# Will this change to a Trainium2 kernel pass its check?

The kernel runs 3 model parts in a row (w2v, aftf, olmo1) on the 8 cores of one Trainium2 chip. It is written with Tile and Bass and kept as a source tree under src/, which a build step joins into one file. The check builds it, runs it in the instruction-level simulator with the race detector on, and compares the outputs with a reference. The source before the change passes.

## The change

~~~diff
--- a/src/aftf/load.py
+++ b/src/aftf/load.py
@@ -3,17 +3,19 @@
 def vectors(K):
     nc, i, s = K.nc, K.ins, K.A["vec2_b"]
     for name, c, n in (("g_a", GA, 8), ("b_a", BA, 8), ("b_q", BQ, 1), ("b_k", BK, 1), ("b_v", BV, 1), ("g_m", GM, 8), ("b_m", BM, 8)):
-        nc.scalar.dma_start(out=s[:, c : c + n], in_=i["aftf_" + name][:].rearrange("(p k) -> p k", k=n))
-    nc.scalar.dma_start(out=s[:, BUP : BUP + 4], in_=i["aftf_b_mup"][:].rearrange("(j p) -> p j", p=128), allow_slow_non_contiguous=True)
-    nc.gpsimd.tensor_copy(K.A["vec2"][:, 0:39], s[:, 0:39])
-    nc.scalar.dma_start(out=K.A["bkrow"][:, :], in_=i["aftf_b_k"][:].unsqueeze(0))
+        nc.sync.dma_start(out=s[:, c : c + n], in_=i["aftf_" + name][:].rearrange("(p k) -> p k", k=n))
+    nc.sync.dma_start(out=s[:, BUP : BUP + 4], in_=i["aftf_b_mup"][:].rearrange("(j p) -> p j", p=128), allow_slow_non_contiguous=True)
+    nc.sync.dma_start(out=K.A["bkrow"][:, :], in_=i["aftf_b_k"][:].unsqueeze(0))
+def cast(K):
+    K.nc.gpsimd.tensor_copy(K.A["vec2"][:, 0:39], K.A["vec2_b"][:, 0:39])
 def biases(K):
     nc, i = K.nc, K.ins
-    nc.scalar.dma_start(out=K.A["bo2"][:, :], in_=i["aftf_b_o"][:].unsqueeze(0).broadcast_to([64, 1024]))
-    nc.scalar.dma_start(out=K.A["bd2"][:, :], in_=i["aftf_b_mdown"][:].unsqueeze(0).broadcast_to([64, 1024]))
+    nc.sync.dma_start(out=K.A["bo2"][:, :], in_=i["aftf_b_o"][:].unsqueeze(0).broadcast_to([64, 1024]))
+    nc.sync.dma_start(out=K.A["bd2"][:, :], in_=i["aftf_b_mdown"][:].unsqueeze(0).broadcast_to([64, 1024]))
+def positions(K):
+    return [blocked(K, "pos", "aftf_pos")]
 def early(K):
     return [
-        blocked(K, "pos", "aftf_pos"),
         *(folded(K, f"w{n}2", "aftf_w_" + n) for n in "kvq"),
         folded(K, "wup2", "aftf_w_mup"),
         blocked(K, "wdn2", "aftf_w_mdown"),
--- a/src/aftf/mix.py
+++ b/src/aftf/mix.py
@@ -1,4 +1,5 @@
 from src.aftf.config import BQ, BV
+from src.aftf.near import columns
 from src.common.section import section
 from src.common.types import ACTF, ALU, AX
 def project(K, s, bank, w, bias_row=None):
@@ -21,8 +22,7 @@
     nc = K.nc
     s.pe.wait(ready)
     for r in range(4):
-        cols = slice(128 * r, 512)
-        step = nc.tensor.matmul(K.A.bank(bank)[:, cols], lhsT=src[:, r, :], rhs=K.A["nearT"][:, r, cols], start=r == 0, stop=r == 3, skip_group_check=True)
+        step = nc.tensor.matmul(K.A.bank(bank)[:, 128 * r : 512], lhsT=src[:, r, :], rhs=K.A["nearT"][:, columns(r)], start=r == 0, stop=r == 3, skip_group_check=True)
     return s.pe.tick(step)
 def run(K):
     nc, a = K.nc, K.A
--- a/src/aftf/near.py
+++ b/src/aftf/near.py
@@ -1,5 +1,8 @@
 from src.common.section import section
 from src.common.types import ACTF, ALU, AX
+def columns(r):
+    start = (0, 512, 896, 1152)[r]
+    return slice(start, start + 512 - 128 * r)
 def run(K):
     nc, a = K.nc, K.A
     pos, nearT, m = a["pos"], a["nearT"], a["negmax"]
@@ -18,7 +21,7 @@
             for t in range(r, 4):
                 step = nc.tensor.transpose(ps[:, 128 * t : 128 * t + 128], pos[:, t, 128 * r : 128 * r + 128], a["ident"][:, :])
             s.dve.wait(s.pe.tick(step))
-            emptied.append(s.dve.tick(nc.vector.tensor_copy(nearT[:, r, 128 * r : 512], ps[:, 128 * r : 512])))
+            emptied.append(s.dve.tick(nc.vector.tensor_copy(nearT[:, columns(r)], ps[:, 128 * r : 512])))
         s.last(s.pe, pos, a["ident"])
         s.last(s.act, m)
         s.last(s.dve, nearT, a.pair[2])
--- a/src/aftf/plan.py
+++ b/src/aftf/plan.py
@@ -2,7 +2,7 @@
 KB = 1024
 PLAN = {
     "pos": (42 * KB, (128, 4, 512), BF16, 0, 9),
-    "nearT": (16 * KB, (128, 4, 512), BF16, 6, 10),
+    "nearT": (156 * KB + 256, (128, 1280), BF16, 0, 10),
     "wq2": (22 * KB, (128, 8, 128), BF16, 0, 10),
     "wk2": (24 * KB, (128, 8, 128), BF16, 0, 10),
     "wv2": (20 * KB, (128, 8, 128), BF16, 0, 10),
@@ -10,7 +10,7 @@
     "wdn2": (34 * KB, (128, 4, 1024), BF16, 0, 14),
     "wo2": (70 * KB, (128, 8, 1024), BF16, 8, 12),
     "x1_s": (123 * KB + 512, (128, 8, 64), BF16, 8, 10),
-    "x1_d": (135 * KB, (128, 8, 512), BF16, 0, 10),
+    "x1_d": (135 * KB, (128, 8, 512), BF16, 7, 10),
     "heT": (62 * KB, (128, 512), BF16, 10, 10),
     "hvT": (63 * KB, (128, 512), BF16, 10, 10),
     "sig": (64 * KB, (128, 512), BF16, 10, 10),
@@ -30,9 +30,9 @@
     "bo2": (199 * KB, (64, 1024), BF16, 5, 8),
     "bd2": (201 * KB, (64, 1024), BF16, 5, 15),
     "vec2": (197 * KB + 160, (128, 40), F32, 0, 15),
-    "vec2_b": (198 * KB, (128, 40), BF16, 0, 5),
+    "vec2_b": (198 * KB, (128, 40), BF16, 0, 7),
     "stg2": (197 * KB + 512, (128, 3, 16), F32, 4, 15),
-    "negmax": (198 * KB + 512, (128, 8), F32, 5, 10),
+    "negmax": (198 * KB + 512, (128, 8), F32, 0, 10),
     "bkrow": (198 * KB + 128, (1, 128), BF16, 0, 10),
 }
 
--- a/src/common/arena.py
+++ b/src/common/arena.py
@@ -17,7 +17,7 @@
         check(plan)
         base = nc.lookup_mloc(slab).addr
         self.t = {n: nc.alloc_sbuf_tensor_at(n, list(s), t, offset=base + o) for n, (o, s, t, _, _) in plan.items()}
-        for name, shape in (("y0_root", [1280, 1024]), ("y1_root", [512, 1024]), ("y2_root", [256, 2048])):
+        for name, shape in (("y0_root", [1280, 1024]), ("y1_root", [512, 1024]), ("y2_root0", [128, 2048]), ("y2_root1", [128, 2048])):
             self.t[name] = nc.dram_tensor(name, shape, BF16)
         self.pair = [nc.alloc_psum_tensor(f"pair{i}", [128, 2, 512], F32) for i in range(PAIRS)]
     def __getitem__(self, name):
--- a/src/common/project.py
+++ b/src/common/project.py
@@ -1,16 +1,22 @@
 from src.common import norms
 from src.common.section import section
 from src.common.types import ALU
-def run(K, p):
-    nc, a = K.nc, K.A
-    mix, w, x, z, T = a[p.mix], a[p.w], a[p.x], a[p.z], p.T
-    sc = a[p.scratch][0:T, p.row, :]
+def matmuls(K, p):
+    nc, a, T = K.nc, K.A, p.T
+    mix, w = a[p.mix], a[p.w]
     with section(K, "project_" + p.x) as s:
         for half in range(2):
+            for r in range(8):
+                cols = slice(512 * half, 512 * half + 512)
+                mm = nc.tensor.matmul(a.bank(p.bank + half)[0:T, :], lhsT=mix[:, r, :], rhs=w[:, r, cols], start=r == 0, stop=r == 7)
+            s.pe.tick(mm)
+        s.last(s.pe, mix, w, a.pair[p.bank // 2])
+def norm(K, p):
+    nc, a, T = K.nc, K.A, p.T
+    x, z, sc = a[p.x], a[p.z], a[p.scratch][0:T, p.row, :]
+    with section(K, "norm_" + p.x) as s:
+        for half in range(2):
             ps, cols = a.bank(p.bank + half), slice(512 * half, 512 * half + 512)
-            for r in range(8):
-                mm = nc.tensor.matmul(ps[0:T, :], lhsT=mix[:, r, :], rhs=w[:, r, cols], start=r == 0, stop=r == 7)
-            s.dve.wait(s.pe.tick(mm))
             s.dve.wait(s.dve.tick(nc.vector.tensor_tensor(out=x[:, cols], in0=x[:, cols], in1=ps[0:T, :], op=ALU.add)))
             ready = s.dve.tick(nc.vector.bn_stats(out=sc[:, 2 + 6 * half : 8 + 6 * half], in_=x[:, cols]))
         ready = norms.rstd(s, nc, sc, p.eps, a["power"][0:T, 0:1], norms.mean_var(s, nc, sc, ready))
@@ -18,7 +24,6 @@
         ready = s.dve.tick(norms.normalize(nc, z[0:T, :], x[:, :], sc))
         s.pool.wait(ready)
         s.pool.tick(nc.gpsimd.tensor_tensor(out=x[:, :], in0=x[:, :], in1=a[p.after][0:T, :], op=ALU.add))
-        s.last(s.pe, mix, w)
         s.last(s.dve, z, a.pair[p.bank // 2])
         s.last(s.pool, x, a[p.scratch], a["power"], a[p.after])
 def columns(K, p):
--- a/src/common/stores.py
+++ b/src/common/stores.py
@@ -5,8 +5,8 @@
         return [(rows(dst, first, step, 32 * rank, 32), src[32 * h : 32 * h + 32, :]) for h, (first, step) in enumerate(stripes)]
     exchange.to_root(K, dst, parts)
 def send_columns(K, dst, src):
-    exchange.to_root(K, dst, lambda rank: [(dst[:, 256 * rank : 256 * rank + 256].rearrange("(i p) n -> p i n", i=2), src[:, :, :])])
-def store(K, out, src):
+    exchange.to_root(K, dst, lambda rank: [(dst[:, 256 * rank : 256 * rank + 256], src[:, :])])
+def store(K, out, src, row=0):
     with K.tc.If(K.rank == 0):
-        K.nc.sync.dma_start(out=K.outs[out][:, :], in_=src[:, :])
+        K.nc.sync.dma_start(out=K.outs[out][row : row + src.shape[0], :], in_=src[:, :])
 
--- a/src/olmo1/down.py
+++ b/src/olmo1/down.py
@@ -5,23 +5,19 @@
     nc.gpsimd.memset(f[:, :], 0.0)
     nc.gpsimd.affine_select(out=f[:, :], in_=f[:, :], pattern=[[-1, 224]], compare_op=ALU.not_equal, fill=1.0, base=96, channel_multiplier=1)
     nc.gpsimd.tensor_copy(b[:, :], f[:, :])
-def run(K):
+def run(K, i):
     nc, a = K.nc, K.A
-    sel, res, y, dn = a["sel"], a["res3"], a["y3"], [a[f"dn{q}"] for q in range(4)]
-    with section(K, "down_olmo1") as s:
-        hid = [a[f"hid3_d{q}"] for q in range(4)]
-        out = [a.bank(4 + 2 * i)[:, 0:256] for i in range(2)]
-        for i in range(2):
-            for r in range(4):
-                nc.tensor.matmul(out[i], lhsT=sel[:, 96 - 32 * r : 224 - 32 * r], rhs=res[:, 4 * i + r, :], start=r == 0, stop=False)
+    sel, res, y, out = a["sel"], a["res3"], a[f"y3_{i}"], a.bank(4 + 2 * i)[:, 0:256]
+    with section(K, f"down_olmo1_{i}") as s:
+        for r in range(4):
+            nc.tensor.matmul(out, lhsT=sel[:, 96 - 32 * r : 224 - 32 * r], rhs=res[:, 4 * i + r, :], start=r == 0, stop=False)
         for j in range(8):
-            for i in range(2):
-                for r in range(8):
-                    c = 256 * (j % 2) + 128 * i
-                    step = nc.tensor.matmul(out[i], lhsT=hid[j // 2][:, r, c : c + 128], rhs=dn[j // 2][:, r, j % 2, :], start=False, stop=j == 7 and r == 7)
-                if j == 7:
-                    s.dve.wait(s.pe.tick(step))
-                    s.dve.tick(nc.vector.tensor_copy(y[:, i, :], out[i]))
-        s.last(s.pe, *hid, sel, res, *dn)
-        s.last(s.dve, y, a.pair[2], a.pair[3])
+            hid, dn, c = a[f"hid3_d{j // 2}"], a[f"dn{j // 2}"], 256 * (j % 2) + 128 * i
+            for r in range(8):
+                step = nc.tensor.matmul(out, lhsT=hid[:, r, c : c + 128], rhs=dn[:, r, j % 2, :], start=False, stop=j == 7 and r == 7)
+            s.last(s.pe, hid, dn)
+        s.dve.wait(s.pe.tick(step))
+        s.dve.tick(nc.vector.tensor_copy(y[:, :], out))
+        s.last(s.pe, sel, res)
+        s.last(s.dve, y, a.pair[2 + i])
 
--- a/src/olmo1/load.py
+++ b/src/olmo1/load.py
@@ -1,7 +1,8 @@
 def vectors(K):
     nc, s = K.nc, K.A["vec3_b"]
-    nc.scalar.dma_start(out=s[:, :].rearrange("p (h k) -> p h k", h=2), in_=K.ins["olmo1_g_m"][:].rearrange("(h p k) -> p h k", h=2, k=8))
-    nc.gpsimd.tensor_copy(K.A["vec3"][:, :], s[:, :])
+    nc.sync.dma_start(out=s[:, :].rearrange("p (h k) -> p h k", h=2), in_=K.ins["olmo1_g_m"][:].rearrange("(h p k) -> p h k", h=2, k=8))
+def cast(K):
+    K.nc.gpsimd.tensor_copy(K.A["vec3"][:, :], K.A["vec3_b"][:, :])
 def gate_up(K, q):
     c, loads = slice(256 * q, 256 * q + 256), []
     for w, src in (("gate", "w_gate"), ("upw", "w_up")):
--- a/src/olmo1/plan.py
+++ b/src/olmo1/plan.py
@@ -3,8 +3,8 @@
 GATE_AT = (0, 46, 86, 70)
 DOWN_AT = (26, 34, 181, 143)
 PLAN = {
-    **{f"gate{i}": (GATE_AT[i] * KB, (128, 2, 8, 256), BF16, (8, 9, 12, 13)[i], 16) for i in range(4)},
-    **{f"upw{i}": (GATE_AT[i] * KB + 8 * KB, (128, 2, 8, 256), BF16, (8, 9, 12, 13)[i], 16) for i in range(4)},
+    **{f"gate{i}": (GATE_AT[i] * KB, (128, 2, 8, 256), BF16, (2, 2, 12, 13)[i], 16) for i in range(4)},
+    **{f"upw{i}": (GATE_AT[i] * KB + 8 * KB, (128, 2, 8, 256), BF16, (2, 2, 12, 13)[i], 16) for i in range(4)},
     **{f"dn{i}": (DOWN_AT[i] * KB, (128, 8, 2, 256), BF16, (15, 15, 14, 14)[i], 17) for i in range(4)},
     "z3_s": (67 * KB, (128, 16, 32), BF16, 15, 16),
     "z3_d": (135 * KB, (128, 8, 512), BF16, 11, 16),
@@ -15,7 +15,7 @@
     **{f"hid3_d{q}": ((102 + 8 * q) * KB, (128, 8, 512), BF16, 16, 17) for q in range(4)},
     "sg0": (178 * KB, (128, 256), F32, 16, 16),
     "sg1": (179 * KB, (128, 256), F32, 16, 16),
-    "y3": (177 * KB, (128, 2, 256), BF16, 17, 17),
+    **{f"y3_{i}": (177 * KB + 512 * i, (128, 256), BF16, 17, 17) for i in range(2)},
     "y2c": (16 * KB, (32, 8, 256), BF16, 15, 17),
     "vec3": (197 * KB + 320, (128, 16), F32, 0, 15),
     "vec3_b": (197 * KB + 384, (128, 16), BF16, 0, 5),
--- a/src/schedule.py
+++ b/src/schedule.py
@@ -22,94 +22,104 @@
             stages(K)
 def stages(K):
     a, load_ = K.A, K.stream.issue
-    A, B, (C, D) = GROUP["A"], GROUP["B"], aftf_groups.STRIPES
+    A, B, (C, D), P = GROUP["A"], GROUP["B"], aftf_groups.STRIPES, aftf_groups.PROJECT
     load_(K, "first", load.first(K))
     load.vectors(K)
     load.biases(K)
+    load_(K, "heads", aftf_load.positions(K) + load.heads(K))
     consts.make(K)
-    with exchange.round_of(K, 9, "h0_d0", "h0_d1", "mixA_d", "mixB_d", "hA_d", "hB_d", "pA_d0", "pA_d1", "x1_d"):
+    with exchange.round_of(K, 7, "h0_d0", "h0_d1", "mixA_d", "mixB_d", "hA_d", "pA_d0", "pA_d1"):
         w2v_enter.run(K, 0)
-        load.cast(K)
+        load.cast(K, 0, 16)
         for b in range(2):
             project.columns(K, w2v_enter.COLUMNS[b])
             gather_rows(K, f"h0_d{b}", f"h0_s{b}")
             if b == 0:
                 w2v_enter.run(K, 1)
+        load.cast(K, 16, 39)
         load.residual(K)
+        near.run(K)
         qkv.run(K, 0)
         qkv.run(K, 1, load.second(K) + aftf_load.early(K))
+        aftf_load.vectors(K)
+        olmo1_load.vectors(K)
+        aftf_load.biases(K)
         both = attend.Attend(K, (w2v.A, w2v.B))
         attend.steps(K, both, 12)
         scatter(K, "mixA_d", "mixA_s")
-        aftf_load.vectors(K)
-        olmo1_load.vectors(K)
-        aftf_load.biases(K)
-        attend.steps(K, both, 3)
-        project.run(K, A)
-        attend.steps(K, both, 2)
+        attend.steps(K, both, 4)
+        project.matmuls(K, A)
+        project.norm(K, A)
         project.columns(K, A)
         gather_rows(K, "hA_d", "hA_s")
-        attend.steps(K, both, 4)
-        mlp.run(K, A, range(4))
+        attend.steps(K, both, 5)
+        mlp.run(K, A, range(4), loads=olmo1_load.gate_up(K, 0) + olmo1_load.gate_up(K, 1))
         mlp.run(K, A, downs=range(4), beside=both)
         scatter(K, "pA_d0", "pA_s0")
         mlp.run(K, A, downs=range(4, 8))
         scatter(K, "pA_d1", "pA_s1")
         scatter(K, "mixB_d", "mixB_s")
-        near.run(K)
+        aftf_load.cast(K)
+        olmo1_load.cast(K)
+    with exchange.round_of(K, 5, "x1_d", "hB_d", "mix2_d", "h2_d0", "h2_d1"):
         finish.run(K, A)
         enter.run(K, a["yA"])
-        load_(K, "olmo1_0", olmo1_load.gate_up(K, 0))
-        project.run(K, B)
+        project.matmuls(K, B)
         project.columns(K, aftf_groups.ENTER)
         gather_rows(K, "x1_d", "x1_s")
+        project.norm(K, B)
         project.columns(K, B)
         gather_rows(K, "hB_d", "hB_s")
         load_(K, "aftf_late", aftf_load.late(K))
-    mix.run(K)
-    mlp.run(K, B, range(4), loads=olmo1_load.gate_up(K, 1))
-    with exchange.round_of(K, 11, "y0_root", "mix2_d", "h2_d0", "h2_d1", "p2_0_d0", "p2_0_d1", "p2_1_d0", "p2_1_d1", "pB_d0", "pB_d1", "z3_d"):
+        mix.run(K)
         scatter(K, "mix2_d", "mix2_s")
-        mlp.run(K, B, downs=(0, 1, 2, 3))
-        project.run(K, aftf_groups.PROJECT)
-        mlp.run(K, B, downs=(4, 5))
+        mlp.run(K, B, range(3))
+        project.matmuls(K, P)
+        project.norm(K, P)
+        mlp.run(K, B, (3,))
         for p in (C, D):
             project.columns(K, p)
             gather_rows(K, p.hd, p.h)
-        mlp.run(K, B, downs=(6, 7))
-        mlp.run(K, C, range(4), range(4), loads=olmo1_load.gate_up(K, 2) + olmo1_load.gate_up(K, 3))
+        mlp.run(K, B, downs=(0, 1, 2, 3))
+    with exchange.round_of(K, 8, "y0_root", "p2_0_d0", "p2_0_d1", "p2_1_d0", "p2_1_d1", "pB_d0", "pB_d1", "z3_d"):
+        mlp.run(K, C, range(4), range(4), loads=olmo1_load.gate_up(K, 3))
         scatter(K, "p2_0_d0", "p2_0_s0")
         mlp.run(K, C, downs=range(4, 8))
         scatter(K, "p2_0_d1", "p2_0_s1")
         mlp.run(K, D, range(4))
         finish.run(K, C)
         olmo1_enter.run(K, a["y2"])
-        mlp.run(K, D, downs=range(2))
+        mlp.run(K, B, downs=(4, 5))
         olmo1_enter.columns(K)
         exchange.gather(K, a["z3_d"][:, :, :], a["z3_s"][:, :, :].rearrange("p c t -> p (c t)"))
+        mlp.run(K, B, downs=(6, 7))
         scatter(K, "pB_d0", "pB_s0")
         scatter(K, "pB_d1", "pB_s1")
-        mlp.run(K, D, downs=range(2, 8))
+        mlp.run(K, D, downs=range(8), loads=olmo1_load.gate_up(K, 2))
         scatter(K, "p2_1_d0", "p2_1_s0")
         scatter(K, "p2_1_d1", "p2_1_s1")
         stores.send_stripes(K, a["y0_root"], w2v.A.stripes, a["yA"])
+        gateup.quarter(K, 0)
         finish.run(K, B)
         finish.run(K, D)
-    with exchange.round_of(K, 8, "y0_root", "y1_root", "res3", "hid3_d0", "hid3_d1", "hid3_d2", "hid3_d3", "y2_root"):
+    with exchange.round_of(K, 9, "y0_root", "y1_root", "res3", "hid3_d0", "hid3_d1", "hid3_d2", "hid3_d3", "y2_root0", "y2_root1"):
         scatter(K, "res3", "y2c")
         down.selector(K)
         load_(K, "olmo1_4", olmo1_load.down(K, 0) + olmo1_load.down(K, 1) + olmo1_load.down(K, 2) + olmo1_load.down(K, 3))
         for q in range(4):
-            gateup.quarter(K, q)
+            if q:
+                gateup.quarter(K, q)
             exchange.gather(K, a[f"hid3_d{q}"][:, :, :], a[f"hid3_s{q}"][:, :, :].rearrange("p j t -> p (j t)"))
-            if q == 0:
+            if q == 1:
                 stores.send_stripes(K, a["y0_root"], w2v.B.stripes, a["yB"])
                 stores.send_stripes(K, a["y1_root"], ((0, 1), (256, 1)), a["y2"])
         stores.store(K, 0, a["y0_root"])
         stores.store(K, 1, a["y1_root"])
-        down.run(K)
-        stores.send_columns(K, a["y2_root"], a["y3"])
-    stores.store(K, 2, a["y2_root"])
+        for i in range(2):
+            down.run(K, i)
+            stores.send_columns(K, a[f"y2_root{i}"], a[f"y3_{i}"])
+    for i in range(2):
+        stores.store(K, 2, a[f"y2_root{i}"], 128 * i)
 def gather_rows(K, dst, src):
     exchange.gather(K, K.A[dst][:, :, :], K.A[src][:, :, :].rearrange("p k t -> p (k t)"))
 def scatter(K, dst, src):
--- a/src/w2v/load.py
+++ b/src/w2v/load.py
@@ -13,16 +13,18 @@
         t = K.A[f"x{g.name}b"]
         for h, (start, step) in enumerate(g.stripes):
             out.append((t, t[32 * h : 32 * h + 32, :], rows(x, start, step, K.rank * 32, 32)))
-    return out + [folded(K, f"w{n}1", "w2v_w_" + n) for n in "vkq"]
+    return out
+def heads(K):
+    return [folded(K, f"w{n}1", "w2v_w_" + n) for n in "vkq"]
 def second(K):
     return [blocked(K, "wo1", "w2v_w_o"), folded(K, "wup1", "w2v_w_up"), blocked(K, "wdn1", "w2v_w_down")]
 def vectors(K):
     nc, i, s = K.nc, K.ins, K.A["vec1_b"]
-    for name, c, n in (("g_a", GA, 8), ("b_a", BA, 8), ("b_q", BQ, 1), ("b_k", BK, 1), ("b_v", BV, 1), ("g_m", GM, 8), ("b_m", BM, 8)):
+    for name, c, n in (("g_a", GA, 8), ("b_a", BA, 8), ("b_v", BV, 1), ("b_k", BK, 1), ("b_q", BQ, 1), ("g_m", GM, 8), ("b_m", BM, 8)):
         nc.scalar.dma_start(out=s[:, c : c + n], in_=i["w2v_" + name][:].rearrange("(p k) -> p k", k=n))
     nc.scalar.dma_start(out=s[:, BUP : BUP + 4], in_=i["w2v_b_up"][:].rearrange("(j p) -> p j", p=128), allow_slow_non_contiguous=True)
-def cast(K):
-    K.nc.gpsimd.tensor_copy(K.A["vec1"][:, 0:39], K.A["vec1_b"][:, 0:39])
+def cast(K, c0, c1):
+    K.nc.gpsimd.tensor_copy(K.A["vec1"][:, c0:c1], K.A["vec1_b"][:, c0:c1])
 def biases(K):
     nc, i, a = K.nc, K.ins, K.A
     nc.scalar.dma_start(out=a["bo1"][:, :], in_=i["w2v_b_o"][:].unsqueeze(0).broadcast_to([96, 1024]))
--- a/src/w2v/plan.py
+++ b/src/w2v/plan.py
@@ -1,22 +1,22 @@
 from src.common.types import BF16, F32
 KB = 1024
 PLAN = {
-    **{f"xe{b}": ((155 + 2 * b) * KB, (80, 1024), BF16, 0, 0) for b in range(2)},
-    **{f"h0_s{b}": (159 * KB + 1280 * b, (128, 8, 80), BF16, 0, 1) for b in range(2)},
+    **{f"xe{b}": ((46 + 2 * b) * KB, (80, 1024), BF16, 0, 0) for b in range(2)},
+    **{f"h0_s{b}": (50 * KB + 1280 * b, (128, 8, 80), BF16, 0, 1) for b in range(2)},
     **{f"h0_d{b}": (10 * KB * b, (128, 8, 640), BF16, 0, 1) for b in range(2)},
     "wq1": (121 * KB, (128, 8, 128), BF16, 0, 1),
     "wk1": (123 * KB, (128, 8, 128), BF16, 0, 1),
     "wv1": (125 * KB, (128, 8, 128), BF16, 0, 1),
     "vT": (190 * KB, (128, 640), BF16, 1, 1),
-    "qA": (46 * KB, (128, 512), BF16, 1, 6),
-    "qB": (47 * KB, (128, 768), BF16, 1, 6),
-    "kT": (48 * KB + 512, (128, 1280), BF16, 1, 6),
-    "v": (51 * KB, (128, 10, 128), BF16, 1, 6),
-    "p0": (54 * KB, (128, 640), BF16, 2, 6),
-    "p1": (54 * KB + 1280, (128, 640), BF16, 2, 6),
-    "p2": (54 * KB + 2560, (128, 640), BF16, 2, 6),
-    "p3": (54 * KB + 3840, (128, 640), BF16, 2, 6),
-    **{f"pT{i}": ((0, 181)[i // 2] * KB + 4480 * (i % 2), (128, 5, 448), BF16, 2, 6) for i in range(4)},
+    "qA": (135 * KB, (128, 512), BF16, 1, 6),
+    "qB": (136 * KB, (128, 768), BF16, 1, 6),
+    "kT": (137 * KB + 512, (128, 1280), BF16, 1, 6),
+    "v": (140 * KB, (128, 10, 128), BF16, 1, 6),
+    "p0": (142 * KB + 512, (128, 640), BF16, 2, 6),
+    "p1": (142 * KB + 1792, (128, 640), BF16, 2, 6),
+    "p2": (142 * KB + 3072, (128, 640), BF16, 2, 6),
+    "p3": (142 * KB + 4352, (128, 640), BF16, 2, 6),
+    **{f"pT{i}": ((181 * KB, 147 * KB + 512)[i // 2] + 4480 * (i % 2), (128, 5, 448), BF16, 2, 6) for i in range(4)},
     "wo1": (70 * KB, (128, 8, 1024), BF16, 0, 7),
     "wup1": (86 * KB, (128, 8, 512), BF16, 0, 9),
     "wdn1": (94 * KB, (128, 4, 1024), BF16, 0, 11),
@@ -31,8 +31,8 @@
     "hA_s": (121 * KB, (128, 8, 64), BF16, 4, 6),
     "hB_s": (122 * KB, (128, 8, 96), BF16, 7, 9),
     "hA_d": (127 * KB, (128, 8, 512), BF16, 0, 6),
-    "hB_d": (143 * KB, (128, 8, 768), BF16, 0, 9),
-    "hidA": (155 * KB, (128, 4, 512), BF16, 6, 6),
+    "hB_d": (143 * KB, (128, 8, 768), BF16, 7, 9),
+    "hidA": (159 * KB, (128, 4, 512), BF16, 6, 6),
     "hidB": (159 * KB, (128, 4, 768), BF16, 9, 11),
     **{f"pA_s{h}": (165 * KB + 4096 * h, (128, 8, 256), BF16, 6, 8) for h in range(2)},
     **{f"pA_d{h}": (173 * KB + 4096 * h, (128, 8, 256), BF16, 0, 8) for h in range(2)},
@@ -40,7 +40,7 @@
     **{f"pB_d{h}": (143 * KB + 6144 * h, (128, 8, 384), BF16, 11, 13) for h in range(2)},
     "yA": (193 * KB, (64, 1024), BF16, 8, 10),
     "yB": (195 * KB, (96, 1024), BF16, 13, 14),
-    "vec1_b": (199 * KB, (128, 40), BF16, 0, 0),
+    "vec1_b": (199 * KB, (128, 40), BF16, 0, 1),
     "vec1": (197 * KB, (128, 40), F32, 0, 13),
     "bo1": (66 * KB, (96, 1024), BF16, 0, 1),
     "bd1": (68 * KB, (96, 1024), BF16, 0, 13),
~~~

## Review

The diff moves nearT to 156 KB + 256, opens negmax from phase 0 and gives x1_d phases 7 to 10 in src/aftf/plan.py. Which other tiles of this plan lie in those bytes, and in which phases are they live?

~~~text
$ cat -n src/aftf/plan.py | sed -n '1,60p'
1	from src.common.types import BF16, F32
2	KB = 1024
3	PLAN = {
4	    "pos": (42 * KB, (128, 4, 512), BF16, 0, 9),
5	    "nearT": (16 * KB, (128, 4, 512), BF16, 6, 10),
6	    "wq2": (22 * KB, (128, 8, 128), BF16, 0, 10),
7	    "wk2": (24 * KB, (128, 8, 128), BF16, 0, 10),
8	    "wv2": (20 * KB, (128, 8, 128), BF16, 0, 10),
9	    "wup2": (26 * KB, (128, 8, 512), BF16, 0, 14),
10	    "wdn2": (34 * KB, (128, 4, 1024), BF16, 0, 14),
11	    "wo2": (70 * KB, (128, 8, 1024), BF16, 8, 12),
12	    "x1_s": (123 * KB + 512, (128, 8, 64), BF16, 8, 10),
13	    "x1_d": (135 * KB, (128, 8, 512), BF16, 0, 10),
14	    "heT": (62 * KB, (128, 512), BF16, 10, 10),
15	    "hvT": (63 * KB, (128, 512), BF16, 10, 10),
16	    "sig": (64 * KB, (128, 512), BF16, 10, 10),
17	    "heN": (65 * KB, (128, 4, 128), BF16, 10, 10),
18	    "hvN": (66 * KB, (128, 4, 128), BF16, 10, 10),
19	    "rden": (114 * KB, (128, 512), F32, 10, 10),
20	    "mix2_s": (119 * KB, (128, 8, 64), BF16, 10, 12),
21	    "mix2_d": (120 * KB, (128, 8, 64), BF16, 10, 12),
22	    "xC": (110 * KB, (64, 1024), F32, 8, 15),
23	    "zg2": (205 * KB, (64, 1024), BF16, 8, 15),
24	    **{f"h2_s{h}": (124 * KB + 512 + 512 * h, (128, 8, 32), BF16, 12, 14) for h in range(2)},
25	    **{f"h2_d{h}": ((127 + 4 * h) * KB, (128, 8, 256), BF16, 10, 14) for h in range(2)},
26	    **{f"hid2_{h}": ((155 + 2 * h) * KB, (128, 4, 256), BF16, 14, 14) for h in range(2)},
27	    **{f"p2_{h}_s{j}": ((165 + 4 * h + 2 * j) * KB, (128, 8, 128), BF16, 14, 15) for h in range(2) for j in range(2)},
28	    **{f"p2_{h}_d{j}": ((173 + 4 * h + 2 * j) * KB, (128, 8, 128), BF16, 10, 15) for h in range(2) for j in range(2)},
29	    "y2": (42 * KB, (64, 1024), BF16, 15, 17),
30	    "bo2": (199 * KB, (64, 1024), BF16, 5, 8),
31	    "bd2": (201 * KB, (64, 1024), BF16, 5, 15),
32	    "vec2": (197 * KB + 160, (128, 40), F32, 0, 15),
33	    "vec2_b": (198 * KB, (128, 40), BF16, 0, 5),
34	    "stg2": (197 * KB + 512, (128, 3, 16), F32, 4, 15),
35	    "negmax": (198 * KB + 512, (128, 8), F32, 5, 10),
36	    "bkrow": (198 * KB + 128, (1, 128), BF16, 0, 10),
37	}
~~~

Line 26 answers for nearT: hid2_0 and hid2_1 lie at 155 to 159 KB, live in phase 14. Apart from the bytes asked about, by lines 27 and 28 p2_{h}_s{j} spans 165 to 173 KB and p2_{h}_d{j} 173 to 181 KB, ending in phase 15. The diff puts gateup.quarter(K, 0) ahead of finish.run(K, D), and its olmo1 hunk shows sg0 at 178 KB. Which phase-16 tiles lie in those bytes?

~~~text
$ cat -n src/olmo1/plan.py | sed -n '1,40p'
1	from src.common.types import BF16, F32
2	KB = 1024
3	GATE_AT = (0, 46, 86, 70)
4	DOWN_AT = (26, 34, 181, 143)
5	PLAN = {
6	    **{f"gate{i}": (GATE_AT[i] * KB, (128, 2, 8, 256), BF16, (8, 9, 12, 13)[i], 16) for i in range(4)},
7	    **{f"upw{i}": (GATE_AT[i] * KB + 8 * KB, (128, 2, 8, 256), BF16, (8, 9, 12, 13)[i], 16) for i in range(4)},
8	    **{f"dn{i}": (DOWN_AT[i] * KB, (128, 8, 2, 256), BF16, (15, 15, 14, 14)[i], 17) for i in range(4)},
9	    "z3_s": (67 * KB, (128, 16, 32), BF16, 15, 16),
10	    "z3_d": (135 * KB, (128, 8, 512), BF16, 11, 16),
11	    "sel": (44 * KB, (32, 224), BF16, 14, 17),
12	    "sel_f": (45 * KB, (32, 224), F32, 14, 14),
13	    "res3": (20 * KB, (32, 8, 256), BF16, 16, 17),
14	    **{f"hid3_s{q}": ((173 + q) * KB, (128, 2, 256), BF16, 16, 17) for q in range(4)},
15	    **{f"hid3_d{q}": ((102 + 8 * q) * KB, (128, 8, 512), BF16, 16, 17) for q in range(4)},
16	    "sg0": (178 * KB, (128, 256), F32, 16, 16),
17	    "sg1": (179 * KB, (128, 256), F32, 16, 16),
18	    "y3": (177 * KB, (128, 2, 256), BF16, 17, 17),
19	    "y2c": (16 * KB, (32, 8, 256), BF16, 15, 17),
20	    "vec3": (197 * KB + 320, (128, 16), F32, 0, 15),
21	    "vec3_b": (197 * KB + 384, (128, 16), BF16, 0, 5),
22	}
~~~

By lines 14, 16 and 17, hid3_s0 lies at 173 to 174 KB, sg0 at 178 and sg1 at 179 KB, inside p2_0_d0, p2_1_d0 and p2_1_d1. Hazard: the advanced gateup.quarter(K, 0) overwriting arriving partial sums. Which tiles does quarter write, on which engines, and what does it wait for?

~~~text
$ cat -n src/olmo1/gateup.py | sed -n '1,40p'
1	from src.common.section import section
2	from src.common.types import ACTF, ALU
3	def quarter(K, q):
4	    nc, a = K.nc, K.A
5	    z, hid = a["z3_d"], a[f"hid3_s{q}"]
6	    names = (f"gate{q}", f"upw{q}")
7	    with section(K, f"gateup{q}") as s:
8	        for j in range(2):
9	            ps, sg = a.pair[(2 * q + j) % 4], a[f"sg{j}"]
10	            for i, w in enumerate(names):
11	                for c in range(16):
12	                    lhsT = a[w][:, c // 8, c % 8, 128 * j : 128 * j + 128]
13	                    step = nc.tensor.matmul(ps[:, i, 0:256], lhsT=lhsT, rhs=z[:, :, 32 * c : 32 * c + 32], start=c == 0, stop=c == 15)
14	                full = s.pe.tick(step)
15	                if i == 0:
16	                    s.act.wait(full)
17	                    ready = s.act.tick(nc.scalar.activation(out=sg[:, :], in_=ps[:, 0, 0:256], func=ACTF.Silu))
18	            s.dve.wait(full, ready)
19	            done = s.dve.tick(nc.vector.tensor_tensor(out=hid[:, j, :], in0=sg[:, :], in1=ps[:, 1, 0:256], op=ALU.mult))
20	            s.free(done, a.pair[(2 * q + j) % 4], sg)
21	        s.last(s.pe, z, *(a[w] for w in names))
22	        s.last(s.dve, hid)
~~~

The diff leaves finish.run(K, D) behind gateup.quarter(K, 0), so the readers of the received partial sums matter to the overlap with sg0 and sg1 that the plans showed. Which tiles does finish.run read, on which engine, and after which wait?

~~~text
$ cat -n src/common/finish.py | sed -n '1,40p'
1	from src.common.section import section
2	from src.common.types import ALU
3	def run(K, p):
4	    nc, a, T = K.nc, K.A, p.T
5	    x, y, rows = a[p.x], a[p.y], slice(p.at, p.at + T)
6	    with section(K, "finish_" + p.y) as s:
7	        for half in range(2):
8	            ps, cols = a.bank(p.bank + half), slice(512 * half, 512 * half + 512)
9	            pd = a[f"{p.pd}{half}"]
10	            for j in range(4):
11	                for r in range(8):
12	                    mm = nc.tensor.matmul(ps[rows, 128 * j : 128 * j + 128], lhsT=pd[:, r, T * j : T * j + T], rhs=a["ident"][:, :], start=r == 0, stop=r == 7)
13	            s.dve.wait(s.pe.tick(mm))
14	            s.dve.tick(nc.vector.tensor_tensor(out=y[rows, cols], in0=x[rows, cols], in1=ps[rows, :], op=ALU.add))
15	            s.last(s.pe, pd, a["ident"])
16	        s.last(s.dve, x, y, a.pair[p.bank // 2])
~~~

gateup.py lines 15 to 19 write sg0 and sg1 by scalar activation and hid3_s0 by vector multiply, with visible waits on matmuls; finish.py lines 9 to 13 later read p2_1_d0 and p2_1_d1 on the tensor engine. From both files' section import: does section add any order between tiles that share bytes?

~~~text
$ cat -n src/common/section.py | sed -n '1,70p'
1	from contextlib import contextmanager
2	ENGINES = ("tensor", "scalar", "vector", "gpsimd")
3	def whole(t):
4	    return t[tuple(slice(None) for _ in t.shape)]
5	class Clock:
6	    def __init__(self, section, engine, sem):
7	        self.section, self.engine, self.sem, self.n, self.seen = section, engine, sem, 0, {}
8	    def tick(self, step):
9	        step.then_inc(self.sem, 1)
10	        self.n += 1
11	        return self, self.n
12	    def wait(self, *marks):
13	        for clock, n in marks:
14	            if clock.section is self.section and self.seen.get(clock, 0) < n:
15	                self.seen[clock] = n
16	                self.engine.wait_ge(clock.sem, n)
17	class Section:
18	    def __init__(self, nc, sems, done):
19	        self.done, self.at_end, self.loads = done, {}, {}
20	        self.sp = Clock(self, nc.sync, None)
21	        self.clocks = [Clock(self, getattr(nc, e), sem) for e, sem in zip(ENGINES, sems)]
22	        self.pe, self.act, self.dve, self.pool = self.clocks
23	    def free(self, mark, *tensors):
24	        self.done.setdefault((mark[0].sem, mark[1]), []).extend(map(whole, tensors))
25	    def last(self, clock, *tensors):
26	        for t in tensors:
27	            self.at_end[clock, t.name] = t
28	    def close(self):
29	        for (clock, _), t in self.at_end.items():
30	            self.free((clock, clock.n), t)
31	        for c in self.clocks:
32	            if c.n:
33	                self.done.setdefault((c.sem, c.n), [])
34	@contextmanager
35	def section(K, name):
36	    done = {}
37	    with K.nc.named_scope(name), K.tc.tile_critical(name=name, done=done):
38	        s = Section(K.nc, K.sems, done)
39	        yield s
40	        s.close()
~~~

section.py line 37 opens tile_critical with a dict of done marks and tensors; lines 12 to 16 add the section's own waits on its marks, and none of them looks at the plan. From the diff's exchange.round_of lists, which open p2_1_d0 and p2_1_d1: how is the remote write into them issued, ordered against other accesses, and completed?

~~~text
$ cat -n src/common/exchange.py | sed -n '1,80p'
1	from contextlib import contextmanager
2	from concourse import mybir
3	from concourse.replica_groups import get_cc_xor_peer_info
4	from src.common.section import whole
5	from src.common.types import CORES, GROUPS
6	@contextmanager
7	def round_of(K, transfers, *filled):
8	    outs = [whole(K.A[n]) for n in filled]
9	    with K.tc.collective(replica_groups=GROUPS, shared_outs=outs, sems=transfers) as cc:
10	        K.round = (cc, iter(cc.sems))
11	        yield
12	        assert next(K.round[1], None) is None, "the round has transfers left"
13	def send(K, dst, src, **how):
14	    cc, sems = K.round
15	    arrived = next(sems)
16	    with K.nc.named_scope("send_" + src.tensor.name):
17	        inc = cc.remote_dma_broadcast_einops(dst, src, remote_sem=arrived, **how)
18	        cc.wait_inc(arrived, inc, acquire=[dst])
19	def gather(K, dst, src):
20	    send(K, dst, src, repeat="R p c -> S p R c")
21	def scatter(K, dst, src):
22	    send(K, dst, src, rearrange="R p S c -> S p R c")
23	def to_root(K, dst, parts):
24	    cc, sems = K.round
25	    arrived = next(sems)
26	    for place, src in parts(0):
27	        K.nc.gpsimd.dma_start(out=place, in_=src)
28	    for arm in K.tc.SwitchCoreId([mybir.EngineType.Pool], n=128):
29	        rank = arm.logical % CORES
30	        if rank:
31	            peer = get_cc_xor_peer_info(arm.logical, rank)
32	            for place, src in parts(rank):
33	                cc.remote_dma(place, src, remote_sem=arrived, pid=peer.peer_pid, routing_id=peer.peer_routing_id, dma_engine_mask=peer.peer_dma_mask)
34	        else:
35	            masks = [get_cc_xor_peer_info(arm.logical + r, r).peer_dma_mask for r in range(1, CORES)]
36	            cc.wait_entry_barrier(synchronizes=[whole(dst)])
37	            cc.wait_inc(arrived, len(parts(0)) * sum(m.bit_count() for m in masks), acquire=[whole(dst)])
~~~

exchange.py lines 9 to 18 give the receivers to tc.collective as shared_outs, and acquire them at wait_inc after the remote broadcast; they show no test of shared bytes. Following check(plan) and alloc_sbuf_tensor_at in the diff's arena hunk: what does the plan check test, and do tiles release their bytes anywhere?

~~~text
$ cat -n src/common/arena.py | sed -n '1,60p'
1	from src.common.types import BF16, F32
2	SIZE = 207 * 1024
3	PAIRS = 4
4	def width(shape, dtype):
5	    n = 4 if dtype == F32 else 2
6	    for d in shape[1:]:
7	        n *= d
8	    return n
9	def check(plan):
10	    rows = [(o, o + width(s, t), a, b, n) for n, (o, s, t, a, b) in plan.items()]
11	    for i, (lo, hi, a, b, n) in enumerate(rows):
12	        assert hi <= SIZE and lo % 32 == 0, f"{n} ends at {hi}"
13	        for lo2, hi2, a2, b2, n2 in rows[:i]:
14	            assert hi <= lo2 or hi2 <= lo or b < a2 or b2 < a, f"{n} and {n2} share bytes in stages {max(a, a2)}..{min(b, b2)}"
15	class Arena:
16	    def __init__(self, nc, slab, plan):
17	        check(plan)
18	        base = nc.lookup_mloc(slab).addr
19	        self.t = {n: nc.alloc_sbuf_tensor_at(n, list(s), t, offset=base + o) for n, (o, s, t, _, _) in plan.items()}
20	        for name, shape in (("y0_root", [1280, 1024]), ("y1_root", [512, 1024]), ("y2_root", [256, 2048])):
21	            self.t[name] = nc.dram_tensor(name, shape, BF16)
22	        self.pair = [nc.alloc_psum_tensor(f"pair{i}", [128, 2, 512], F32) for i in range(PAIRS)]
23	    def __getitem__(self, name):
24	        return self.t[name]
25	    def bank(self, i):
26	        return self.pair[i // 2][:, i % 2, :]
27	    def half(self, i):
28	        return self.pair[i // 2][:, i % 2, :].bitcast(BF16)
~~~

arena.py lines 9 to 14 test size, alignment and byte ranges, and let rows share bytes if their written stage numbers do not meet; the order of the calls is not tested and the arena releases no bytes, so the advanced sg0 and sg1 escape it. Following section.py's tile_critical and exchange.py's shared_outs: where do the pages say how overlapping bytes, done marks and shared outputs are tracked?

~~~text
$ grep -rnE 'tile_critical|shared_outs|stale|overlapp|alloc_sbuf_tensor_at' docs
(library or docs, not printed)
~~~

The search pointed to docs/trainium-docs/programming-models/02-tile.md, lines 86 to 89 and 154 to 160: by line 154, tensors that alloc_sbuf_tensor_at placed on shared bytes under different names count as aliases (a kernel's own SBTensorHandle aside), and Tile orders accesses to them both for work that is in no body and where a body begins or ends. Does that order follow the traced order for sg0 against p2_1_d0, and what becomes of the overwritten tensor?

~~~text
$ cat -n docs/trainium-docs/programming-models/02-tile.md | sed -n '84,162p'
(library or docs, not printed)
~~~

02-tile.md lines 153 and 154 answer: with done=, Tile holds a body's instruction behind earlier work on its tensors, and at the body's edges it also orders accesses to such aliases. That likely puts sg0 and sg1 after the arrival and before finish D, without a race. Those two lines name no ownership check. Which simulator lines decide whether such a read is refused, or only yields non-finite values?

~~~text
$ grep -rnE 'require_finite|nan_check|check_nan|uninitiali[sz]ed|non-finite|nonfinite|stale_read|owner_of|another tensor|detect_uninit' lib/concourse
(library or docs, not printed)
~~~

The list names check_uninitialized_reads and require_finite, with bass_interp.py line 5033 and bass_interp_rust.pyi line 15, but does not show whether a read through one tensor of bytes written through another is reported. Which lines tie an uninitialized read to the tensor that last wrote the bytes?

~~~text
$ grep -rnE 'check_uninitialized_reads|[Uu]ninit(ialized)?[ _-]?read|last written (by|through|as)|written (by|through) (a|an)?(other|different)|shadow.*(owner|alias|tensor)|NonfiniteError|reads? .*overwritten by' lib/concourse
(library or docs, not printed)
~~~

bass_interp_rust.pyi lines 461 to 463 answer: by default a simulated read raises if its bytes were never written or were last written as another tensor's. Still open from finish.py line 9 is the receiver's name, a[f"{p.pd}{half}"]. Which prefix does the last of aftf_groups.STRIPES, named in the schedule hunk, carry, and who else uses p2_ tiles?

~~~text
$ grep -rnE 'STRIPES|pd=|p\.pd|p2_|"sg[01]|"sg\{' src
src/olmo1/gateup.py:9:            ps, sg = a.pair[(2 * q + j) % 4], a[f"sg{j}"]
src/olmo1/plan.py:16:    "sg0": (178 * KB, (128, 256), F32, 16, 16),
src/olmo1/plan.py:17:    "sg1": (179 * KB, (128, 256), F32, 16, 16),
src/schedule.py:25:    A, B, (C, D) = GROUP["A"], GROUP["B"], aftf_groups.STRIPES
src/schedule.py:71:    with exchange.round_of(K, 11, "y0_root", "mix2_d", "h2_d0", "h2_d1", "p2_0_d0", "p2_0_d1", "p2_1_d0", "p2_1_d1", "pB_d0", "pB_d1", "z3_d"):
src/schedule.py:81:        scatter(K, "p2_0_d0", "p2_0_s0")
src/schedule.py:83:        scatter(K, "p2_0_d1", "p2_0_s1")
src/schedule.py:93:        scatter(K, "p2_1_d0", "p2_1_s0")
src/schedule.py:94:        scatter(K, "p2_1_d1", "p2_1_s1")
src/common/finish.py:9:            pd = a[f"{p.pd}{half}"]
src/aftf/config.py:1:D, HID, TOKENS, STRIPES, MINE = 1024, 4096, 512, 2, 64
src/aftf/groups.py:8:        wdn="wdn2", ps=f"p2_{h}_s", pd=f"p2_{h}_d", x="xC", y="y2",
src/aftf/groups.py:10:STRIPES = (stripe(0), stripe(1))
src/aftf/plan.py:27:    **{f"p2_{h}_s{j}": ((165 + 4 * h + 2 * j) * KB, (128, 8, 128), BF16, 14, 15) for h in range(2) for j in range(2)},
src/aftf/plan.py:28:    **{f"p2_{h}_d{j}": ((173 + 4 * h + 2 * j) * KB, (128, 8, 128), BF16, 10, 15) for h in range(2) for j in range(2)},
src/w2v/groups.py:8:        after="bd1", bank=bank, hd=f"h{n}_d", wup="wup1", hid="hid" + n, bup=BUP, wdn="wdn1", ps=f"p{n}_s", pd=f"p{n}_d", y="y" + n, at=0,
~~~

The last result closes the receiver's name: groups.py lines 8 and 10 make stripe(1), bound to D by schedule.py line 25, read p2_1_d0 and p2_1_d1. The sg tiles of the changed order lie on those bytes before that read. Does the check report a bad read, or likely non-finite values first?

## Verdict

1. The change moves gateup.quarter(K, 0) between scatter(p2_1_d0, p2_1_d1) and finish.run(K, D). Before, it stood in the next round, after finish D.
2. olmo1/plan.py lines 16 and 17 place sg0 at 178 to 179 KB and sg1 at 179 to 180 KB. aftf/plan.py line 28 gives p2_1_d0 177 to 179 KB and p2_1_d1 179 to 181 KB. groups.py lines 8 and 10 and finish.py lines 9 to 12 show that finish D reads both.
3. For rows that share bytes, arena.py line 14 goes by the written stage numbers, here 16 against 15, so the build's plan check accepts the new order.
4. gateup.py line 17 writes sg through the scalar engine. By 02-tile.md line 154 Tile orders accesses to tensors that alloc_sbuf_tensor_at placed on shared bytes under different names, for work that is in no body and where a body begins or ends (a kernel's own SBTensorHandle aside), so the write likely follows the acquire in exchange.py line 18 and precedes finish D: no race and no cycle, but the partial sums are destroyed.
5. hid3_s0 at 173 KB shares p2_0_d0; the changed schedule has finish C earlier, so that overlap is likely harmless.
6. The simulator stub bass_interp_rust.pyi, lines 461 to 463, describes a check, on by default, that raises when a read finds bytes never written or last written as another tensor's. It likely fires at the matmul of finish D, ahead of non-finite or wrong values.
7. Still open: the moved vector loads, psum banks of the split norm, packed nearT and early gate loads. They weigh less than step 2.

Forecast: bad read.

## The check

~~~text
tile_stack_w2v_aftf_olmo1.py: 35 modules, 1055 lines
E   concourse.bass_interp.WorkerFailure: Worker process crashed during simulation: 1 (exit code 1), 2 (exit code 1), 3 (exit code 1), 4 (exit code 1), 5 (exit code 1), 6 (exit code 1), 7 (exit code 1), 8 (exit code 1)
E   Worker 1 raised RuntimeError: Attempt to read data for sbuf tensor timed_kernel/p2_1_d0_187 (id: 100) accessed memory that's potentially conflicting with
E     - timed_kernel/sg0_222 (debug: Some(OpDebugInfo(OpDebugInfoData { op_name: None, tensorizer_id: None, filename: Some("tile_stack_w2v_aftf_olmo1.py"), lineno: Some(384), bass_funcname: Some("common_arena__Arena.__init__"), kernel_name: Some("test_tile_stack_w2v_aftf_olmo1:timed_kernel"), 
E    [len(self.mem_ids) = 141]
E   caused by RuntimeError: in instruction I-2673: OpDebugInfo(OpDebugInfoData { op_name: None, tensorizer_id: None, filename: Some("tile_stack_w2v_aftf_olmo1.py"), lineno: Some(460), bass_funcname: Some("common_finish__run"), kernel_name: Some("test_tile_stack_w2v_aftf_olmo1:timed_kernel/finish_y2"), 
E   (The other workers' errors are in this exception's `raised`, and on stderr.)
1 failed
~~~

## Finding the cause

The run answered: sg0 does give a bad read, named as p2_1_d0 read in finish_y2 against sg0. One way to keep quarter 0 ahead of finish D is to give sg0 and sg1 other bytes. From their plan rows: which tiles of all plans lie where, and which bytes are free in stages 15 and 16?

~~~text
$ grep -rnE 'KB.*(BF16|F32)' src
src/olmo1/plan.py:6:    **{f"gate{i}": (GATE_AT[i] * KB, (128, 2, 8, 256), BF16, (2, 2, 12, 13)[i], 16) for i in range(4)},
src/olmo1/plan.py:7:    **{f"upw{i}": (GATE_AT[i] * KB + 8 * KB, (128, 2, 8, 256), BF16, (2, 2, 12, 13)[i], 16) for i in range(4)},
src/olmo1/plan.py:8:    **{f"dn{i}": (DOWN_AT[i] * KB, (128, 8, 2, 256), BF16, (15, 15, 14, 14)[i], 17) for i in range(4)},
src/olmo1/plan.py:9:    "z3_s": (67 * KB, (128, 16, 32), BF16, 15, 16),
src/olmo1/plan.py:10:    "z3_d": (135 * KB, (128, 8, 512), BF16, 11, 16),
src/olmo1/plan.py:11:    "sel": (44 * KB, (32, 224), BF16, 14, 17),
src/olmo1/plan.py:12:    "sel_f": (45 * KB, (32, 224), F32, 14, 14),
src/olmo1/plan.py:13:    "res3": (20 * KB, (32, 8, 256), BF16, 16, 17),
src/olmo1/plan.py:14:    **{f"hid3_s{q}": ((173 + q) * KB, (128, 2, 256), BF16, 16, 17) for q in range(4)},
src/olmo1/plan.py:15:    **{f"hid3_d{q}": ((102 + 8 * q) * KB, (128, 8, 512), BF16, 16, 17) for q in range(4)},
src/olmo1/plan.py:16:    "sg0": (178 * KB, (128, 256), F32, 16, 16),
src/olmo1/plan.py:17:    "sg1": (179 * KB, (128, 256), F32, 16, 16),
src/olmo1/plan.py:18:    **{f"y3_{i}": (177 * KB + 512 * i, (128, 256), BF16, 17, 17) for i in range(2)},
src/olmo1/plan.py:19:    "y2c": (16 * KB, (32, 8, 256), BF16, 15, 17),
src/olmo1/plan.py:20:    "vec3": (197 * KB + 320, (128, 16), F32, 0, 15),
src/olmo1/plan.py:21:    "vec3_b": (197 * KB + 384, (128, 16), BF16, 0, 5),
src/common/consts.py:4:    "ident": (203 * KB, (128, 128), BF16, 0, 17),
src/common/consts.py:5:    "power": (203 * KB + 256, (128, 8), F32, 0, 17),
src/common/consts.py:6:    "ones": (204 * KB, (1, 512), BF16, 0, 17),
src/common/consts.py:7:    "ident_f": (64 * KB + 512, (128, 128), F32, 0, 0),
src/aftf/plan.py:4:    "pos": (42 * KB, (128, 4, 512), BF16, 0, 9),
src/aftf/plan.py:5:    "nearT": (156 * KB + 256, (128, 1280), BF16, 0, 10),
src/aftf/plan.py:6:    "wq2": (22 * KB, (128, 8, 128), BF16, 0, 10),
src/aftf/plan.py:7:    "wk2": (24 * KB, (128, 8, 128), BF16, 0, 10),
src/aftf/plan.py:8:    "wv2": (20 * KB, (128, 8, 128), BF16, 0, 10),
src/aftf/plan.py:9:    "wup2": (26 * KB, (128, 8, 512), BF16, 0, 14),
src/aftf/plan.py:10:    "wdn2": (34 * KB, (128, 4, 1024), BF16, 0, 14),
src/aftf/plan.py:11:    "wo2": (70 * KB, (128, 8, 1024), BF16, 8, 12),
src/aftf/plan.py:12:    "x1_s": (123 * KB + 512, (128, 8, 64), BF16, 8, 10),
src/aftf/plan.py:13:    "x1_d": (135 * KB, (128, 8, 512), BF16, 7, 10),
src/aftf/plan.py:14:    "heT": (62 * KB, (128, 512), BF16, 10, 10),
src/aftf/plan.py:15:    "hvT": (63 * KB, (128, 512), BF16, 10, 10),
src/aftf/plan.py:16:    "sig": (64 * KB, (128, 512), BF16, 10, 10),
src/aftf/plan.py:17:    "heN": (65 * KB, (128, 4, 128), BF16, 10, 10),
src/aftf/plan.py:18:    "hvN": (66 * KB, (128, 4, 128), BF16, 10, 10),
src/aftf/plan.py:19:    "rden": (114 * KB, (128, 512), F32, 10, 10),
src/aftf/plan.py:20:    "mix2_s": (119 * KB, (128, 8, 64), BF16, 10, 12),
src/aftf/plan.py:21:    "mix2_d": (120 * KB, (128, 8, 64), BF16, 10, 12),
src/aftf/plan.py:22:    "xC": (110 * KB, (64, 1024), F32, 8, 15),
src/aftf/plan.py:23:    "zg2": (205 * KB, (64, 1024), BF16, 8, 15),
(100 lines in all)
~~~

The rows printed show, in src/olmo1/plan.py, src/aftf/plan.py and consts.py, no tile at 159 to 165 KB in stages 15 and 16, but the list broke off before src/w2v/plan.py, named in the diff. Which w2v tiles lie at 159 to 165 KB, and until which stage?

~~~text
$ cat -n src/w2v/plan.py | sed -n '1,56p'
1	from src.common.types import BF16, F32
2	KB = 1024
3	PLAN = {
4	    **{f"xe{b}": ((46 + 2 * b) * KB, (80, 1024), BF16, 0, 0) for b in range(2)},
5	    **{f"h0_s{b}": (50 * KB + 1280 * b, (128, 8, 80), BF16, 0, 1) for b in range(2)},
6	    **{f"h0_d{b}": (10 * KB * b, (128, 8, 640), BF16, 0, 1) for b in range(2)},
7	    "wq1": (121 * KB, (128, 8, 128), BF16, 0, 1),
8	    "wk1": (123 * KB, (128, 8, 128), BF16, 0, 1),
9	    "wv1": (125 * KB, (128, 8, 128), BF16, 0, 1),
10	    "vT": (190 * KB, (128, 640), BF16, 1, 1),
11	    "qA": (135 * KB, (128, 512), BF16, 1, 6),
12	    "qB": (136 * KB, (128, 768), BF16, 1, 6),
13	    "kT": (137 * KB + 512, (128, 1280), BF16, 1, 6),
14	    "v": (140 * KB, (128, 10, 128), BF16, 1, 6),
15	    "p0": (142 * KB + 512, (128, 640), BF16, 2, 6),
16	    "p1": (142 * KB + 1792, (128, 640), BF16, 2, 6),
17	    "p2": (142 * KB + 3072, (128, 640), BF16, 2, 6),
18	    "p3": (142 * KB + 4352, (128, 640), BF16, 2, 6),
19	    **{f"pT{i}": ((181 * KB, 147 * KB + 512)[i // 2] + 4480 * (i % 2), (128, 5, 448), BF16, 2, 6) for i in range(4)},
20	    "wo1": (70 * KB, (128, 8, 1024), BF16, 0, 7),
21	    "wup1": (86 * KB, (128, 8, 512), BF16, 0, 9),
22	    "wdn1": (94 * KB, (128, 4, 1024), BF16, 0, 11),
23	    "xA": (102 * KB, (64, 1024), F32, 0, 8),
24	    "xB": (106 * KB, (96, 1024), F32, 0, 13),
25	    "xAb": (110 * KB, (64, 1024), BF16, 0, 1),
26	    "xBb": (112 * KB, (96, 1024), BF16, 0, 1),
27	    "mixA_s": (114 * KB, (128, 8, 64), BF16, 2, 4),
28	    "mixA_d": (115 * KB, (128, 8, 64), BF16, 0, 4),
29	    "mixB_s": (116 * KB, (128, 8, 96), BF16, 3, 7),
30	    "mixB_d": (117 * KB + 512, (128, 8, 96), BF16, 0, 7),
31	    "hA_s": (121 * KB, (128, 8, 64), BF16, 4, 6),
32	    "hB_s": (122 * KB, (128, 8, 96), BF16, 7, 9),
33	    "hA_d": (127 * KB, (128, 8, 512), BF16, 0, 6),
34	    "hB_d": (143 * KB, (128, 8, 768), BF16, 7, 9),
35	    "hidA": (159 * KB, (128, 4, 512), BF16, 6, 6),
36	    "hidB": (159 * KB, (128, 4, 768), BF16, 9, 11),
37	    **{f"pA_s{h}": (165 * KB + 4096 * h, (128, 8, 256), BF16, 6, 8) for h in range(2)},
38	    **{f"pA_d{h}": (173 * KB + 4096 * h, (128, 8, 256), BF16, 0, 8) for h in range(2)},
39	    **{f"pB_s{h}": (181 * KB + 6144 * h, (128, 8, 384), BF16, 11, 13) for h in range(2)},
40	    **{f"pB_d{h}": (143 * KB + 6144 * h, (128, 8, 384), BF16, 11, 13) for h in range(2)},
41	    "yA": (193 * KB, (64, 1024), BF16, 8, 10),
42	    "yB": (195 * KB, (96, 1024), BF16, 13, 14),
43	    "vec1_b": (199 * KB, (128, 40), BF16, 0, 1),
44	    "vec1": (197 * KB, (128, 40), F32, 0, 13),
45	    "bo1": (66 * KB, (96, 1024), BF16, 0, 1),
46	    "bd1": (68 * KB, (96, 1024), BF16, 0, 13),
47	    "st1": (62 * KB + 512, (128, 2, 16), F32, 0, 1),
48	    "stg1": (197 * KB + 768, (128, 2, 16), F32, 4, 13),
49	    "att1": (63 * KB, (128, 20, 4), F32, 2, 6),
50	    "zg": (64 * KB, (96, 1024), BF16, 4, 7),
51	}
~~~

src/w2v/plan.py answers: at 159 to 165 KB lie hidA and hidB, with rows ending in stages 6 and 11, and the changed schedule has the last reader of hidB, mlp.run(K, B, downs=(6, 7)), ahead of gateup.quarter(K, 0), so sg0 and sg1 fit at 159 and 160 KB. The read that failed should be cured there, but the split norm stayed open. Which banks do B, ENTER and the columns between matmuls and norm use?

~~~text
$ grep -rnE 'bank|half\(|pair\[' src
src/olmo1/down.py:10:    sel, res, y, out = a["sel"], a["res3"], a[f"y3_{i}"], a.bank(4 + 2 * i)[:, 0:256]
src/olmo1/down.py:22:        s.last(s.dve, y, a.pair[2 + i])
src/olmo1/gateup.py:9:            ps, sg = a.pair[(2 * q + j) % 4], a[f"sg{j}"]
src/olmo1/gateup.py:20:            s.free(done, a.pair[(2 * q + j) % 4], sg)
src/olmo1/enter.py:16:    z, z3, vec, ps = a["zg2"], a["z3_s"], a["vec3"], a.half(2)
src/olmo1/enter.py:31:        s.free((s.dve, 1), z3, a.pair[1])
src/common/arena.py:25:    def bank(self, i):
src/common/arena.py:26:        return self.pair[i // 2][:, i % 2, :]
src/common/arena.py:27:    def half(self, i):
src/common/arena.py:28:        return self.pair[i // 2][:, i % 2, :].bitcast(BF16)
src/common/mlp.py:12:        return self.K.A.bank(6 + (self.i - 1) % 2)[:, 0:n]
src/common/mlp.py:16:def up(K, s, p, banks, tiles):
src/common/mlp.py:21:            ps = banks.take(nr * T)
src/common/mlp.py:28:            s.last(s.act, hid, a[p.vec], a.pair[3])
src/common/mlp.py:29:            banks.give(s.act.tick(nc.scalar.activation(out=out, in_=ps, func=ACTF.Gelu_apprx_tanh, bias=b)))
src/common/mlp.py:31:def down(K, s, p, banks, tiles):
src/common/mlp.py:34:    s.pe.wait(*banks.emptied[-1:])
src/common/mlp.py:37:            ps = banks.take(nr * T)
src/common/mlp.py:40:            e, copy = ((s.dve, nc.vector.tensor_copy), (s.act, nc.scalar.copy))[banks.i % 2]
src/common/mlp.py:44:            s.last(e, out, a.pair[3])
src/common/mlp.py:45:            banks.give(e.tick(copy(out[:, r0 : r0 + nr, T * (j % 4) : T * (j % 4) + T], ps.rearrange("p (s t) -> p s t", t=T))))
src/common/mlp.py:50:        banks = Banks(K, s)
src/common/mlp.py:53:        for other, steps in ((None, up(K, s, p, banks, ups)), (beside, down(K, s, p, banks, downs))):
src/common/mlp.py:55:                if banks.i == 1:
src/common/project.py:11:                mm = nc.tensor.matmul(a.bank(p.bank + half)[0:T, :], lhsT=mix[:, r, :], rhs=w[:, r, cols], start=r == 0, stop=r == 7)
src/common/project.py:13:        s.last(s.pe, mix, w, a.pair[p.bank // 2])
src/common/project.py:19:            ps, cols = a.bank(p.bank + half), slice(512 * half, 512 * half + 512)
src/common/project.py:27:        s.last(s.dve, z, a.pair[p.bank // 2])
src/common/project.py:31:    z, h, vec, ps = a[p.z], a[p.h], a[p.vec], a.half(p.bank + 2)
src/common/project.py:42:        s.last(s.dve, h, vec, a.pair[p.bank // 2 + 1])
src/common/finish.py:8:            ps, cols = a.bank(p.bank + half), slice(512 * half, 512 * half + 512)
src/common/finish.py:16:        s.last(s.dve, x, y, a.pair[p.bank // 2])
src/aftf/mix.py:5:def project(K, s, bank, w, bias_row=None):
src/aftf/mix.py:8:    ps = a.bank(bank)
src/aftf/mix.py:21:def weigh(K, s, bank, src, ready):
src/aftf/mix.py:25:        step = nc.tensor.matmul(K.A.bank(bank)[:, 128 * r : 512], lhsT=src[:, r, :], rhs=K.A["nearT"][:, columns(r)], start=r == 0, stop=r == 3, skip_group_check=True)
src/aftf/mix.py:40:        he = flip(K, s, a.half(3)[:, 0:512], heT, heN, heavy)
src/aftf/mix.py:44:        hv = flip(K, s, a.half(0)[:, 0:512], hvT, hvN, both)
src/aftf/mix.py:46:        part = s.dve.tick(nc.vector.reciprocal(rden[:, :], a.bank(4)))
src/aftf/mix.py:48:        part = s.dve.tick(nc.vector.tensor_tensor(out=rden[:, :], in0=rden[:, :], in1=a.bank(5), op=ALU.mult))
(74 lines in all)
~~~

The list shows project.columns at half(p.bank + 2) and finish at p.bank, yet broke off before the w2v values and did not print ENTER's. columns(ENTER) stands between matmuls(B) and norm(B). Which bank numbers do the group rows in src/w2v give to B?

~~~text
$ grep -rnE 'bank|group\(|GROUP|COLUMNS|T=' src/w2v
src/w2v/groups.py:4:def names(g, bank):
src/w2v/groups.py:7:        T=g.mine, mix=f"mix{n}_d", w="wo1", x="x" + n, z="zg", h=f"h{n}_s", scratch="stg1", row="AB".index(n), vec="vec1", gain=GM, bias=BM, eps=EPS,
src/w2v/groups.py:8:        after="bd1", bank=bank, hd=f"h{n}_d", wup="wup1", hid="hid" + n, bup=BUP, wdn="wdn1", ps=f"p{n}_s", pd=f"p{n}_d", y="y" + n, at=0,
src/w2v/groups.py:10:GROUP = {"A": names(A, 0), "B": names(B, 0)}
src/w2v/enter.py:6:COLUMNS = [SimpleNamespace(T=80, at=0, z=f"xe{b}", h=f"h0_s{b}", vec="vec1", gain=GA, bias=BA, bank=2 * b) for b in range(2)]
src/w2v/attend.py:47:            step = nc.tensor.matmul(out, lhsT=q[rows, cols], rhs=kT[rows, c : c + 320], start=True, stop=True)
src/w2v/attend.py:62:def flip(K, s, i, ready, bank_free):
src/w2v/attend.py:64:    s.pe.wait(ready, *bank_free)
src/w2v/attend.py:80:def mix(K, s, g, b, ready, bank_free):
src/w2v/attend.py:82:    out, mixed = a.bank(5)[:, 0:n], a[f"mix{g.name}_s"]
src/w2v/attend.py:83:    s.pe.wait(*ready, *bank_free)
src/w2v/attend.py:87:            step = nc.tensor.matmul(out[rows, :], lhsT=a["v"][:, 5 * b + r, rows], rhs=pT[:, r, 0:n], start=r == 0, stop=r == 4)
src/w2v/qkv.py:28:            step = nc.tensor.matmul(ps[:, half, 0:n], lhsT=a[w][:, k, :], rhs=parts(h, k)[half], start=k == 0, stop=k == 7)
src/w2v/qkv.py:38:        moves = [(g, c, bank, odd, n, 2) for g, odd in (("qA", 1), ("qB", 0)) for c, bank, n in ((0, 0, 256), (256, 1, 64))]
src/w2v/qkv.py:42:    for g, c, bank, c0, n, by in moves:
src/w2v/qkv.py:43:        src = ps[:, bank, c0 : c0 + n] if by == 1 else ps[:, bank, 0 : 2 * n].rearrange("p (n two) -> p n two", two=2)[:, :, c0]
~~~

The stripe rows printed earlier pointed to src/aftf/groups.py. Which bank number does ENTER carry there, so that the bank of its columns can be set against the sums that matmuls(B) leaves for norm(B)?

~~~text
$ cat -n src/aftf/groups.py | sed -n '1,24p'
1	from types import SimpleNamespace
2	from src.aftf.config import BA, BM, BUP, EPS, GA, GM, MINE
3	ENTER = SimpleNamespace(T=MINE, at=0, z="zg2", h="x1_s", vec="vec2", gain=GA, bias=BA, bank=0)
4	PROJECT = SimpleNamespace(T=MINE, mix="mix2_d", w="wo2", x="xC", z="zg2", scratch="stg2", row=1, eps=EPS, after="bd2", bank=0)
5	def stripe(h):
6	    return SimpleNamespace(
7	        T=32, at=32 * h, z="zg2", h=f"h2_s{h}", vec="vec2", gain=GM, bias=BM, bank=2 * h, hd=f"h2_d{h}", wup="wup2", hid=f"hid2_{h}", bup=BUP,
8	        wdn="wdn2", ps=f"p2_{h}_s", pd=f"p2_{h}_d", x="xC", y="y2",
9	    )
10	STRIPES = (stripe(0), stripe(1))
~~~

The lines answer: B is given bank 0, so its sums lie in pair 0, and columns(ENTER) uses half(2), in pair 1; that hazard is closed. What remains of the failed read is the place of sg0 and sg1. Does the kernel pass with them at 159 and 160 KB and quarter 0 still early?

The message names p2_1_d0, read in finish_y2, on bytes last written through sg0. The changed src/schedule.py calls gateup.quarter(K, 0) after the scatters into p2_1_d0 and p2_1_d1 and before finish.run(K, D). gateup.py line 17 writes sg0 and sg1, which src/olmo1/plan.py puts at 178 to 180 KB; p2_1_d0 holds 177 to 179 KB and p2_1_d1 179 to 181 KB. finish.py lines 9 to 12 then read both for D. The rows still say stage 16 for sg and 15 for p2, so check(plan) accepts them. The moved quarter call set it off. In the printed plans the rows at 159 to 161 KB are those of hidA and hidB, ending at 11 at the latest, and the changed schedule has the last reader of hidB, mlp.run(K, B, downs=(6, 7)), before gateup.quarter(K, 0), so the two tiles can lie there.

~~~diff
--- a/src/olmo1/plan.py
+++ b/src/olmo1/plan.py
@@ -13,8 +13,8 @@
     "res3": (20 * KB, (32, 8, 256), BF16, 16, 17),
     **{f"hid3_s{q}": ((173 + q) * KB, (128, 2, 256), BF16, 16, 17) for q in range(4)},
     **{f"hid3_d{q}": ((102 + 8 * q) * KB, (128, 8, 512), BF16, 16, 17) for q in range(4)},
-    "sg0": (178 * KB, (128, 256), F32, 16, 16),
-    "sg1": (179 * KB, (128, 256), F32, 16, 16),
+    "sg0": (159 * KB, (128, 256), F32, 15, 16),
+    "sg1": (160 * KB, (128, 256), F32, 15, 16),
     **{f"y3_{i}": (177 * KB + 512 * i, (128, 256), BF16, 17, 17) for i in range(2)},
     "y2c": (16 * KB, (32, 8, 256), BF16, 15, 17),
     "vec3": (197 * KB + 320, (128, 16), F32, 0, 15),
~~~

The plan check should accept the rows, finish_y2 should find p2_1_d0 and p2_1_d1 intact, and the kernel likely passes. The overlap of hid3_s0 with p2_0_d0 stays harmless, since finish C stands before quarter 0. Risk remains in later code that the stopped run did not reach.

~~~text
tile_stack_w2v_aftf_olmo1.py: 35 modules, 1055 lines
Relative error of output 0 in the simulator: 3.563e-03
Relative error of output 1 in the simulator: 4.766e-03
Relative error of output 2 in the simulator: 5.773e-03
1 passed
~~~

## Why

The change moved gateup.quarter(K, 0) in src/schedule.py ahead of finish.run(K, D), while src/olmo1/plan.py still placed sg0 and sg1 at 178 to 180 KB. There sg0 lies in p2_1_d0 and sg1 in p2_1_d1, which finish D reads afterwards. The rows gave stage 16 to sg0 and sg1 and ended p2_1_d0 and p2_1_d1 at 15, so check(plan) accepted them. The failed run named p2_1_d0, read in finish_y2, against sg0. With sg0 and sg1 at 159 and 160 KB the kernel passed, quarter 0 still early; both tiles moved together, so the runs do not isolate sg1's part.

The kernel failed where quarter 0 wrote sg0 over bytes of p2_1_d0 before finish D read them; it passed before the change, with finish D first, and after the patch, with sg0 and sg1 on other bytes.

Read before the verdict: src/aftf/plan.py:1-60, src/olmo1/plan.py:1-40, src/olmo1/gateup.py:1-40, src/common/finish.py:1-40, src/common/section.py:1-70, src/common/exchange.py:1-80, src/common/arena.py:1-60, docs/trainium-docs/programming-models/02-tile.md:84-162.
